# Will this change to a Trainium2 kernel pass its check?

The kernel runs 3 model parts in a row (f5, fnetb, gmlpl) on the 8 cores of one Trainium2 chip. It is written with Tile and Bass and kept as a source tree under src/, which a build step joins into one file. The check builds it, runs it in the instruction-level simulator with the race detector on, and compares the outputs with a reference. The source before the change passes.

## The change

~~~diff
--- a/src/f5/attention.py
+++ b/src/f5/attention.py
@@ -1,5 +1,6 @@
 from concourse import mybir
-from src.f5.config import E, KT, SCALE, T
+from src.common.warm import warm
+from src.f5.config import E, KT, SCALE, T, WARM_TOP
 ALU, ACTF, AX = mybir.AluOpType, mybir.ActivationFunctionType, mybir.AxisListType
 HALF = T // 2
 UNITS = 4
@@ -72,6 +73,7 @@
     ahead = iter([(n, i) for n in range(UNITS) for i in range(3)] + [None] * AHEAD)
     for _ in range(AHEAD):
         at.maximum(*next(ahead))
+        warm(nc, arena, consts, 4, WARM_TOP)
     q, v = late(nc, arena, s, b)
     for n in range(UNITS):
         at.row(n)
--- a/src/f5/config.py
+++ b/src/f5/config.py
@@ -5,5 +5,6 @@
 EPS = 1e-6
 SCALE = 0.125
 PER_CORE = D // CORES
-WARM_MOD, WARM_ROPE, WARM_MIX, WARM_NORM, WARM_END = 60, 12, 14, 16, 0
+WARM_MOD, WARM_ROPE, WARM_MIX, WARM_NORM, WARM_END = 60, 16, 30, 16, 12
+WARM_TOP = 3
 
--- a/src/fnetb/config.py
+++ b/src/fnetb/config.py
@@ -3,5 +3,5 @@
 KD, KF, SLOTS = D // 128, HALF_FF // 128, T // MINE
 EPS = 1e-6
 HALF_D = D // 2
-WARM_NORM, WARM_END = 14, (66, 66)
+WARM_NORM, WARM_END = 15, (74, 74)
 
--- a/src/fnetb/plan.py
+++ b/src/fnetb/plan.py
@@ -11,7 +11,7 @@
         self.up = [Cols(arena, region, f"fn_up{i}", [128, KD, HALF_FF], 2) for i, region in enumerate((first, second))]
         self.down = [Rows(arena, region, f"fn_down{i}", [128, KF, D], 2) for i, region in enumerate((first, second))]
         lay(Region(zones["f5"][0], 4096), ct_rows=([128, 2, SLOTS * 128], BF16), ct_turn=([128, 2, SLOTS, 128], BF16))
-        lay(Region(*zones["proj"]), rows=([1, 5 * D], BF16), ga=([128, D], BF16), gb=([128, D], BF16), bb=([128, D], BF16))
+        lay(Region(*zones["proj"]), rows=([128, 5 * D], BF16), ga=([128, D], BF16), gb=([128, D], BF16), bb=([128, D], BF16))
         lay(Region(*zones["act"]), x0=([128, SLOTS, D], BF16), uT=([128, KD, 2 * MINE], BF16), z=([128, D], F32), zn=([128, D], BF16),
             xT=([128, KD, MINE], BF16), hT=([128, KF, MINE], BF16), part0=([128, HALF_D], BF16), part1=([128, HALF_D], BF16),
             recv0=([128, HALF_D], BF16), recv1=([128, HALF_D], BF16), res=([128, D], F32))
--- a/src/fnetb/tables.py
+++ b/src/fnetb/tables.py
@@ -1,14 +1,15 @@
-def turn(nc, arena, s, f, consts, bank):
+def permute(nc, s, f):
     rows = f.ct_rows[:, :, :].rearrange("t w (a c u p) -> t w a u c p", a=2, c=8, u=2)
     for j in range(4):
         dst = f.ct_turn[:, :, j, :].rearrange("t w (c p) -> t w c p", c=8)
-        last = s.up("pool", nc.gpsimd.tensor_copy(dst, rows[:, :, 1 - j // 2, j % 2, :, :]))
-    s.wait(nc.tensor, last)
+        s.up("pool", nc.gpsimd.tensor_copy(dst, rows[:, :, 1 - j // 2, j % 2, :, :]))
+    s.keep(f.ct_rows[:, :, :], f.ct_turn[:, :, :, :], by="pool")
+def turn(nc, arena, s, f, consts, bank):
     for part in range(2):
         out = arena.bank16(bank + part, 512)
         for j in range(4):
             ins = nc.tensor.transpose(out[:, j * 128 : (j + 1) * 128], f.ct_turn[:, part, j, :], consts.eye)
         s.wait(nc.scalar, s.up("pe", ins))
         s.up("act", nc.scalar.mul(f.ct[:, :, part, :], out.rearrange("p (j t) -> p j t", j=4), (1.0, -1.0)[part]))
-    s.keep(f.ct_rows[:, :, :], f.ct_turn[:, :, :, :], f.ct[:, :, :, :], consts.all[:, :], *arena.banks(bank, bank + 1), by="pe act pool")
+    s.keep(f.ct_turn[:, :, :, :], f.ct[:, :, :, :], consts.all[:, :], *arena.banks(bank, bank + 1), by="pe act")
 
--- a/src/fnetb/vectors.py
+++ b/src/fnetb/vectors.py
@@ -2,7 +2,7 @@
 ROWS = ("g_a", "b_a", "b_down", "g_b", "b_b")
 def load(f, ins, i):
     names = [f"fnetb_b_m{i}down" if r == "b_down" else f"fnetb_{r}{i}" for r in ROWS]
-    return [(f.rows[:, n * D : (n + 1) * D], ins[name].unsqueeze(0)) for n, name in enumerate(names)]
+    return [(f.rows[0:1, n * D : (n + 1) * D], ins[name].unsqueeze(0)) for n, name in enumerate(names)]
 def spread(nc, arena, s, f, consts):
     read = []
     for n, (dst, parts) in enumerate(((f.ga, (0,)), (f.bab, (1, 2)), (f.gb, (3,)), (f.bb, (4,)))):
@@ -12,7 +12,7 @@
         for h in range(2):
             for part in parts:
                 at = part * D + h * HALF_D
-                last = nc.tensor.matmul(arena.bank(pair + h, HALF_D), consts.ones[0:1, :], f.rows[:, at : at + HALF_D], start=part == parts[0], stop=part == parts[-1])
+                last = nc.tensor.matmul(arena.bank(pair + h, HALF_D), consts.ones[:, :], f.rows[:, at : at + HALF_D], start=part == parts[0], stop=part == parts[-1])
         s.wait(nc.scalar, s.up("pe", last))
         src = arena.psum[pair // 2][:, :].rearrange("p (h c) -> p h c", h=2)[:, :, 0:HALF_D]
         read.append(s.up("act", nc.scalar.copy(dst[:, :].rearrange("p (h c) -> p h c", h=2), src), dst[:, :]))
--- a/src/schedule.py
+++ b/src/schedule.py
@@ -92,14 +92,16 @@
             stream.hold()
             stream.load(b.w_down.loads(ins["f5_w_down"]) + weights[0][0:1])
             scatter_columns(cc, b.mixR, b.mixT)
-        with sections.open("tables", "pe act pool") as s:
-            tables.turn(nc, arena, s, f, consts, 6)
+        with sections.open("permute", "pool") as s:
+            tables.permute(nc, s, f)
         keep_warm(nc, arena, sections, consts, 4, WARM_MIX)
         with open_to(tc, f.x0[:, :, :], f.xp[64:, :], sems=2) as cc:
             with sections.open("tail", "pe act dve pool") as s:
                 tail.run(nc, arena, s, b, consts, cols, stream)
+            nc.gpsimd.memset(f.rows[:, :], 0.0)
             stream.together(vectors.load(f, ins, 0))
             with sections.open("vectors0", "pe act") as s:
+                tables.turn(nc, arena, s, f, consts, 6)
                 vectors.spread(nc, arena, s, f, consts)
             keep_warm(nc, arena, sections, consts, 4, WARM_END)
             to_sibling(tc, cc, [(f.xp[64:, :], b.y[0:64, :])], 1)
@@ -117,6 +119,9 @@
             with open_to(tc, f.recv0[:, :], f.recv1[:, :], sems=2, tied=False) as cc:
                 with sections.open(f"fnet{i}", "pe act dve pool") as s:
                     fnet.run(nc, arena, s, f, cols, consts, i, stream)
+                if i == 0:
+                    with sections.open("vectors1", "pe act") as s:
+                        vectors.spread(nc, arena, s, f, consts)
                 keep_warm(nc, arena, sections, consts, 2, FN_WARM_END[i])
                 for h in range(2):
                     to_sibling(tc, cc, [(f.recv[h][0:64, :], f.part[h][64:, :]), (f.recv[h][64:, :], f.part[h][0:64, :])], h)
@@ -127,8 +132,6 @@
                     share_tokens(cc, f.x1, f.nx16[0:64, :])
                 with sections.open("residual", "pool") as s:
                     norm2.residual(nc, s, f)
-                with sections.open("vectors1", "pe act") as s:
-                    vectors.spread(nc, arena, s, f, consts)
                 stream.hold()
                 stream.load(weights[1][1:])
                 stored_by_first(tc, blocks_of(outs[0][:, 0:768], b.y0, 3) + blocks_of(outs[0][:, 768:], b.y0_rest, 3))
~~~

## Review

The diff moves the table turn, adds a memset of f.rows, and moves the vectors1 section in src/schedule.py. Which sections, streams and collectives stand in lines 1 to 80 of src/schedule.py before the change?

~~~text
$ cat -n src/schedule.py | sed -n '1,80p'
1	from concourse import bass, mybir
2	from src.common.arena import F32, Arena, Region
3	from src.common.columns import Columns
4	from src.common.consts import Consts
5	from src.common.exchange import gather_columns, gather_halves, open_to, scatter_columns, scatter_rows, share_tokens, stored_by_first, to_first, to_sibling
6	from src.common.section import Sections
7	from src.common.stream import Stream, chunks
8	from src.common.warm import keep_warm
9	from src.f5 import attention, front, modulate, project, tail
10	from src.f5.config import BLOCK, D, WARM_END, WARM_MIX, WARM_MOD
11	from src.f5.plan import Buffers
12	from src.fnetb import layer as fnet
13	from src.fnetb import loads, norm2, tables, vectors
14	from src.fnetb.config import WARM_END as FN_WARM_END
15	from src.fnetb.plan import Buffers as FnetBuffers
16	from src.gmlpl import gate, total
17	from src.gmlpl import norm as gm_norm
18	from src.gmlpl import project as gm_project
19	from src.gmlpl import tables as gm_tables
20	from src.gmlpl.config import MINE, WARM_PARTS
21	from src.gmlpl.plan import Buffers as GmlpBuffers
22	ORDERED = (mybir.EngineType.PE, mybir.EngineType.Activation, mybir.EngineType.DVE, mybir.EngineType.Pool, mybir.EngineType.SP)
23	K = 1024
24	ZONES = dict(ffn=(0, 64 * K), fnet=(64 * K, 54 * K), proj=(118 * K, 16 * K), front=(134 * K, 49 * K), f5=(183 * K, 15 * K + 512), small=(198 * K + 512, 512), const=(199 * K, 5 * K), ct=(204 * K, 2 * K), act=(158 * K, 25 * K))
25	def first_loads(nc, stream, b, early, cols, consts, ins):
26	    x = [(dst, chunks(ins["f5_x"][256 * (2 - i) : 256 * (3 - i), :])) for i, dst in enumerate(b.x.all())]
27	    cs = [(b.cs[:, i, 2 * a : 2 * a + 2, :], chunks(ins["f5_" + n][256 * (2 - a) : 256 * (3 - a), :])) for i, n in enumerate(("cos", "sin")) for a in range(3)]
28	    names = [("b_q", "f5_b_q"), ("b_k", "f5_b_k")] + [(f"{v}_a{i}", f"fnetb_{v}_a{i}") for i in (0, 1) for v in "gb"] + [("g_g", "gmlpl_g_a0"), ("g_b", "gmlpl_b_a0")]
29	    names += [("b_up", "f5_b_up"), ("b_up0", "fnetb_b_m0up"), ("b_up1", "fnetb_b_m1up")]
30	    stream.load([*consts.early(nc), x[0], x[1]])
31	    stream.together([early.load("cond", ins["f5_cond"][0, :]), early.load("b_mod", ins["f5_b_mod"])], nc.scalar)
32	    stream.together(cs)
33	    stream.together([cols.load(name, ins[src]) for name, src in names], nc.scalar)
34	    w_mod = b.w_mod.loads(ins["f5_w_mod"])
35	    stream.load([w_mod[0], x[2], w_mod[1]])
36	    stream.load([(dst[:, :, :], chunks(ins["f5_w_" + n])) for n, dst in (("q", b.wq), ("k", b.wk), ("v", b.wv))])
37	    stream.load([(b.bv[:, :], ins["f5_b_v"].partition_broadcast(128)), *consts.late(nc)])
38	def own_rows(b, ins, me):
39	    return [(b.x_own[BLOCK * i : BLOCK * (i + 1), :], ins["f5_x"][bass.ds(me * BLOCK + 256 * (2 - i), BLOCK), :]) for i in range(3)]
40	def blocks_of(out, rows, n):
41	    return [(out[256 * (n - 1 - k) : 256 * (n - k), :].rearrange("(c i) d -> i c d", i=BLOCK), rows[BLOCK * k : BLOCK * (k + 1), :, :]) for k in range(n)]
42	def gmlp_loads(stream, g, own, ins, me):
43	    w = ins["gmlpl_w_in0"]
44	    for row in (g.bv, g.bpos, g.bout):
45	        stream.tc.nc.gpsimd.memset(row[:, :], 0.0)
46	    wp = ins["gmlpl_w_pos0"].rearrange("(c u q) t -> u c q t", c=8, u=2)
47	    bp = ins["gmlpl_b_pos0"].rearrange("(c u q) o -> o u c q", c=8, u=2)
48	    stream.together([(g.wp_rows[:, u, :], wp[u]) for u in range(2)])
49	    stream.load([(g.w_v[:, :, :], chunks(w[:, bass.ds(me * MINE + 3072, MINE)])), (g.w_u[:, :, :], chunks(w[:, bass.ds(me * MINE, MINE)]))])
50	    stream.load([(g.bv[0:1, :], ins["gmlpl_b_in0"][bass.ds(me * MINE + 3072, MINE)].unsqueeze(0))])
51	    stream.load([own.load("b_u", ins["gmlpl_b_in0"][bass.ds(me * MINE, MINE)])])
52	    stream.load([(dst[:, :], ins["gmlpl_" + n].partition_broadcast(128)) for n, dst in (("g_s0", g.gs), ("b_s0", g.bs))])
53	    stream.together([(g.bpos[0:1, u * 128 : (u + 1) * 128], bp[:, u]) for u in range(2)])
54	    stream.load([(g.w_out[:, :, :], chunks(ins["gmlpl_w_out0"])), (g.bout[0:1, :], ins["gmlpl_b_out0"].unsqueeze(0))])
55	def run(tc, ins, outs):
56	    nc = tc.nc
57	    ins = {k: v[(slice(None),) * len(v.shape)] for k, v in ins.items()}
58	    outs = [v[:, :] for v in outs]
59	    arena = Arena(nc, 206 * K)
60	    const = Region(*ZONES["const"])
61	    consts = Consts(arena, const)
62	    early = Columns(arena, const, "early", [("cond", 8), ("b_mod", 6)])
63	    parts = [("b_q", 1), ("b_k", 1)] + [(f"{v}_a{i}", 6) for i in (0, 1) for v in "gb"]
64	    cols = Columns(arena, const, "vectors", parts + [("g_g", 8), ("g_b", 8), ("b_up", 16), ("b_up0", 12), ("b_up1", 12)])
65	    own = Columns(arena, const, "own", [("b_u", 3)])
66	    b = Buffers(arena, ZONES)
67	    f = FnetBuffers(arena, ZONES)
68	    g = GmlpBuffers(arena, ZONES, 36 * K)
69	    sections, stream = Sections(tc), Stream(tc)
70	    scratch = nc.dram_tensor("gate_rows", [48, 128], F32)
71	    weights = [loads.weights(f, ins, i) for i in range(2)]
72	    with tc.manual_schedule(engines=set(ORDERED)):
73	        first_loads(nc, stream, b, early, cols, consts, ins)
74	        with open_to(tc, b.mod[:, :, :]) as cc:
75	            with sections.open("front", "pe act dve pool") as s:
76	                front.run(nc, arena, s, b, consts, early, cols)
77	            gather_columns(cc, b.mod, b.mod_own)
78	            keep_warm(nc, arena, sections, consts, 7, WARM_MOD, cols=128, at=384)
79	        with open_to(tc, b.mixR[:, :, :]) as cc:
80	            stream.hold()
~~~

Lines 1 to 80 showed the zones, the manual_schedule over five engines and the first loads, but not the changed region. What follows in src/schedule.py from line 80, and what stands between the tables, tail, vectors0, fnet, norm2 and vectors1 sections?

~~~text
$ cat -n src/schedule.py | sed -n '80,159p'
80	            stream.hold()
81	            stream.load(b.w_o.loads(ins["f5_w_o"]) + b.w_up.loads(ins["f5_w_up"]))
82	            with sections.open("project", "pe act dve pool") as s:
83	                project.run(nc, arena, s, b, cols, consts, stream)
84	            nc.gpsimd.memset(b.rows[:, :], 0.0)
85	            stream.together([(b.rows[0:1, n * D : (n + 1) * D], ins[w].unsqueeze(0)) for n, w in enumerate(("f5_b_o", "f5_b_down"))])
86	            modulate.gates(nc, b, scratch)
87	            me = nc.sync.partition_id()
88	            stream.together(own_rows(b, ins, me))
89	            with sections.open("attention", "pe act dve pool") as s:
90	                attention.attend(nc, arena, b, consts, s, project.late)
91	            stream.together(loads.token_tables(f, ins, me, 2 * (me // 2) + (me + 1) % 2))
92	            stream.hold()
93	            stream.load(b.w_down.loads(ins["f5_w_down"]) + weights[0][0:1])
94	            scatter_columns(cc, b.mixR, b.mixT)
95	        with sections.open("tables", "pe act pool") as s:
96	            tables.turn(nc, arena, s, f, consts, 6)
97	        keep_warm(nc, arena, sections, consts, 4, WARM_MIX)
98	        with open_to(tc, f.x0[:, :, :], f.xp[64:, :], sems=2) as cc:
99	            with sections.open("tail", "pe act dve pool") as s:
100	                tail.run(nc, arena, s, b, consts, cols, stream)
101	            stream.together(vectors.load(f, ins, 0))
102	            with sections.open("vectors0", "pe act") as s:
103	                vectors.spread(nc, arena, s, f, consts)
104	            keep_warm(nc, arena, sections, consts, 4, WARM_END)
105	            to_sibling(tc, cc, [(f.xp[64:, :], b.y[0:64, :])], 1)
106	            share_tokens(cc, f.x0, b.y[0:64, :], block=True)
107	        nc.vector.tensor_copy(f.xp[0:64, :], b.y[0:64, :])
108	        with open_to(tc, b.y0[:, :, :], b.y0_rest[:, :, :], sems=2) as cc:
109	            to_first(tc, cc, lambda r: b.y0[:, r, :], b.y[:, :])
110	            to_first(tc, cc, lambda r: b.y0_rest[:, r, :], b.y_rest[:, :], 1)
111	        stream.together(vectors.load(f, ins, 1))
112	        stream.hold()
113	        stream.load(weights[0][1:])
114	        stream.hold(2)
115	        stream.load(weights[1][0:1])
116	        for i in range(2):
117	            with open_to(tc, f.recv0[:, :], f.recv1[:, :], sems=2, tied=False) as cc:
118	                with sections.open(f"fnet{i}", "pe act dve pool") as s:
119	                    fnet.run(nc, arena, s, f, cols, consts, i, stream)
120	                keep_warm(nc, arena, sections, consts, 2, FN_WARM_END[i])
121	                for h in range(2):
122	                    to_sibling(tc, cc, [(f.recv[h][0:64, :], f.part[h][64:, :]), (f.recv[h][64:, :], f.part[h][0:64, :])], h)
123	            if i == 0:
124	                with open_to(tc, f.x1[:, :, :]) as cc:
125	                    with sections.open("between", "dve pool") as s:
126	                        norm2.second_norm(nc, s, f, consts, 0, f.nx16[:, :], stream)
127	                    share_tokens(cc, f.x1, f.nx16[0:64, :])
128	                with sections.open("residual", "pool") as s:
129	                    norm2.residual(nc, s, f)
130	                with sections.open("vectors1", "pe act") as s:
131	                    vectors.spread(nc, arena, s, f, consts)
132	                stream.hold()
133	                stream.load(weights[1][1:])
134	                stored_by_first(tc, blocks_of(outs[0][:, 0:768], b.y0, 3) + blocks_of(outs[0][:, 768:], b.y0_rest, 3))
135	                stream.hold(2)
136	                gmlp_loads(stream, g, own, ins, me)
137	        with open_to(tc, g.xall[:, :, :], g.y1[:, :, :], sems=2) as cc:
138	            with sections.open("own", "dve pool") as s:
139	                gm_norm.own_rows(nc, s, g, consts, norm2.second_norm(nc, s, f, consts, 1, g.xcat[:, 0:768], stream))
140	            gather_halves(cc, g.xall, g.xn[:, :], block=True)
141	            to_first(tc, cc, lambda r: g.y1[:, r, :], g.xcat[0:64, 0:768], 1)
142	        with sections.open("wpos", "pe dve pool") as s:
143	            gm_tables.token_weights(nc, arena, s, g, own, consts, 7)
144	        with open_to(tc, g.vall[:, :, :]) as cc:
145	            with sections.open("project", "pe act dve") as s:
146	                gm_project.run(nc, arena, s, g, cols, own, consts)
147	            gather_columns(cc, g.vall, g.vst)
148	        with open_to(tc, g.recv0[:, :], g.recv1[:, :], sems=2) as cc:
149	            with sections.open("gate", "pe act dve pool") as s:
150	                gate.run(nc, arena, s, g, consts)
151	            keep_warm(nc, arena, sections, consts, 0, WARM_PARTS)
152	            for u in range(2):
153	                scatter_rows(cc, g.recv[u][:, :], g.part[u][:, :], u)
154	        with open_to(tc, g.y2[0][:, :], g.y2[1][:, :], sems=2) as cc:
155	            with sections.open("total", "pe act dve") as s:
156	                total.run(nc, arena, s, g, consts)
157	            stored_by_first(tc, blocks_of(outs[1], g.y1, 2))
158	            for u in range(2):
159	                to_first(tc, cc, lambda r: g.y2[u][16 * r : 16 * r + 16, :], g.y[u][:, :], u)
~~~

Lines 1 to 80 of the schedule showed that sections come from src/common/section.py. How do s.up, s.wait and s.keep count semaphores and order the engines there?

~~~text
$ cat -n src/common/section.py | sed -n '1,80p'
1	from contextlib import contextmanager
2	LINES = ("pe", "act", "dve", "pool", "dma")
3	class Section:
4	    def __init__(self, sems):
5	        self.sems, self.count, self.done, self.kept = sems, dict.fromkeys(sems, 0), {}, []
6	    def up(self, line, ins, *final):
7	        step = 16 if line == "dma" else 1
8	        self.count[line] += step
9	        ins.then_inc(self.sems[line], step)
10	        mark = (self.sems[line], self.count[line])
11	        if final:
12	            self.done.setdefault(mark, []).extend(final)
13	        return mark
14	    def wait(self, engine, *marks):
15	        for mark in marks:
16	            if mark is not None:
17	                engine.wait_ge(*mark)
18	    def keep(self, *tensors, by):
19	        self.kept.append((tensors, by))
20	    def close(self):
21	        for line, n in self.count.items():
22	            if n:
23	                self.done.setdefault((self.sems[line], n), [])
24	        for tensors, by in self.kept:
25	            for line in by.split():
26	                self.done[(self.sems[line], self.count[line])].extend(tensors)
27	class Sections:
28	    def __init__(self, tc):
29	        self.tc, self.turn = tc, dict.fromkeys(LINES, 0)
30	        self.sems = {line: [tc.alloc_semaphore(f"{line}_{i}") for i in range(2)] for line in LINES}
31	    @contextmanager
32	    def open(self, name, lines):
33	        sems = {}
34	        for line in lines.split():
35	            sems[line] = self.sems[line][self.turn[line] % 2]
36	            self.turn[line] += 1
37	        s = Section(sems)
38	        with self.tc.tile_critical(name=name, done=s.done):
39	            yield s
40	            s.close()
~~~

src/schedule.py lines 117 to 131 place vectors1 after between and residual. Hazards so far: vectors1 may overwrite ga, bab, gb, bb before layer 0 reads them; bytes under rows; the two semaphores per line. Which of these tensors does src/fnetb/norm2.py read?

~~~text
$ cat -n src/fnetb/norm2.py | sed -n '1,60p'
1	from concourse import mybir
2	from src.common.norm import Norm
3	from src.fnetb.config import EPS, HALF_D
4	ALU = mybir.AluOpType
5	def second_norm(nc, s, f, consts, i, out16, stream):
6	    norm = Norm(nc, s, EPS, f.stats2[:, :, :], f.mv2[:, :], f.rstd2[:, :], consts.minus_half[:, :])
7	    for h in range(2):
8	        at = slice(h * HALF_D, (h + 1) * HALF_D)
9	        s.wait(nc.vector, s.up("dve", nc.vector.tensor_tensor(f.z[:, at], f.z[:, at], f.recv[h][:, :], ALU.add)))
10	        norm.part(h, f.z[:, at])
11	        if h == 1:
12	            stream.step(nc.vector)
13	    norm.finish()
14	    s.wait(nc.vector, norm.ready)
15	    for h in range(2):
16	        at = slice(h * HALF_D, (h + 1) * HALF_D)
17	        s.wait(nc.vector, s.up("dve", nc.vector.scalar_tensor_tensor(f.z[:, at], f.z[:, at], f.mv2[:, 0:1], f.gb[:, at], ALU.subtract, ALU.mult)))
18	        last = s.up("dve", nc.vector.scalar_tensor_tensor(out16[:, at], f.z[:, at], f.rstd2[:, :], f.bb[:, at], ALU.mult, ALU.add), *((out16,) if i == 0 else ()))
19	    s.keep(f.recv[0][:, :], f.recv[1][:, :], f.stats2[:, :, :], f.mv2[:, :], f.rstd2[:, :], consts.minus_half[:, :], f.z[:, :], f.gb[:, :], f.bb[:, :], by="dve pool")
20	    return last
21	def residual(nc, s, f):
22	    s.wait(nc.gpsimd, s.up("pool", nc.gpsimd.tensor_scalar(f.x2[:, :], f.z[:, :], f.rstd2[:, :], None, ALU.mult)))
23	    s.up("pool", nc.gpsimd.tensor_tensor(f.x2[:, :], f.x2[:, :], f.bb[:, :], ALU.add), f.x2[:, :])
24	    s.keep(f.z[:, :], f.rstd2[:, :], f.bb[:, :], by="pool")
~~~

Section.up counts from zero in each section and Sections alternates two semaphores per line, so each added section shifts the turns. In src/fnetb/layer.py, by which engines are ga, bab, gb or bb kept within the fnet section?

~~~text
$ cat -n src/fnetb/layer.py | sed -n '1,80p'
1	from src.common.norm import Norm
2	from src.common.warm import warm
3	from src.fnetb import ffn, mix, norm1
4	from src.fnetb.config import EPS, WARM_NORM
5	def run(nc, arena, s, f, cols, consts, i, stream):
6	    x, x_own = f.x[i], (f.xp, f.x2)[i]
7	    norm = Norm(nc, s, EPS, f.stats[:, :, :], f.mv[:, :], f.rstd[:, :], consts.minus_half[:, :])
8	    turned = mix.over_tokens(nc, arena, s, f, x, stream)
9	    read = mix.over_features(nc, arena, s, f, x_own, turned, norm)
10	    warm(nc, arena, consts, 2, WARM_NORM)
11	    marks, res = norm1.first_norm(nc, arena, s, f, cols, consts, i, norm)
12	    hidden = ffn.up(nc, arena, s, f, cols, i, marks)
13	    ffn.down(nc, arena, s, f, i, hidden, read, res)
14	    s.keep(x[:, :, :], f.ct[:, :, :, :], f.uT[:, :, :], f.cosd[:, :, :], f.sind[:, :, :], x_own[:, :], f.xT[:, :, :], *f.up[i].all(), *f.down[i].all(),
15	           f.hT[:, :, :], cols.cols[:, :], consts.all[:, :], *arena.banks(*range(8)), by="pe act dve")
16	    s.keep(f.z[:, :], f.zn[:, :], f.res[:, :], f.stats[:, :, :], f.mv[:, :], f.rstd[:, :], f.nbias[:, :], f.ga[:, :], f.bab[:, :],
17	           consts.minus_half[:, :], by="act dve pool")
~~~

layer.py line 16 keeps f.ga and f.bab by act, dve and pool, and norm2.py keeps f.gb and f.bb by dve and pool. The diff shows spread with rows read whole on 128 partitions and with consts.ones whole. What are the remaining lines of src/fnetb/vectors.py, which banks does spread use, and what does its keep name?

~~~text
$ cat -n src/fnetb/vectors.py | sed -n '1,40p'
1	from src.fnetb.config import D, HALF_D
2	ROWS = ("g_a", "b_a", "b_down", "g_b", "b_b")
3	def load(f, ins, i):
4	    names = [f"fnetb_b_m{i}down" if r == "b_down" else f"fnetb_{r}{i}" for r in ROWS]
5	    return [(f.rows[:, n * D : (n + 1) * D], ins[name].unsqueeze(0)) for n, name in enumerate(names)]
6	def spread(nc, arena, s, f, consts):
7	    read = []
8	    for n, (dst, parts) in enumerate(((f.ga, (0,)), (f.bab, (1, 2)), (f.gb, (3,)), (f.bb, (4,)))):
9	        pair = 2 + 2 * (n % 2)
10	        if n >= 2:
11	            s.wait(nc.tensor, read[n - 2])
12	        for h in range(2):
13	            for part in parts:
14	                at = part * D + h * HALF_D
15	                last = nc.tensor.matmul(arena.bank(pair + h, HALF_D), consts.ones[0:1, :], f.rows[:, at : at + HALF_D], start=part == parts[0], stop=part == parts[-1])
16	        s.wait(nc.scalar, s.up("pe", last))
17	        src = arena.psum[pair // 2][:, :].rearrange("p (h c) -> p h c", h=2)[:, :, 0:HALF_D]
18	        read.append(s.up("act", nc.scalar.copy(dst[:, :].rearrange("p (h c) -> p h c", h=2), src), dst[:, :]))
19	    s.keep(f.rows[:, :], consts.ones[:, :], *arena.banks(2, 4), by="pe act")
~~~

How does src/common/arena.py compute the bytes of a shape whose first dimension is 1 or 128, and how does it define bank, banks and bank16?

~~~text
$ cat -n src/common/arena.py | sed -n '1,60p'
1	from concourse import mybir
2	F32, BF16 = mybir.dt.float32, mybir.dt.bfloat16
3	BANK = 512
4	def nbytes(shape, dtype):
5	    n = 4 if dtype == F32 else 2
6	    for s in shape[1:]:
7	        n *= s
8	    return (n + 31) // 32 * 32
9	class Region:
10	    def __init__(self, at, size):
11	        self.at, self.end, self.next = at, at + size, at
12	    def take(self, shape, dtype):
13	        at = self.next
14	        self.next += nbytes(shape, dtype)
15	        assert self.next <= self.end, f"region overflows by {self.next - self.end} bytes"
16	        return at
17	class Arena:
18	    def __init__(self, nc, size):
19	        self.nc = nc
20	        block = nc.alloc_sbuf_tensor("arena", [128, size], mybir.dt.uint8)
21	        self.base, self.size = nc.lookup_mloc(block).addr, size
22	        self.psum = [nc.alloc_psum_tensor(f"banks{i}", [128, 2 * BANK], F32) for i in range(4)]
23	    def place(self, name, at, shape, dtype=BF16):
24	        assert 0 <= at and at + nbytes(shape, dtype) <= self.size, (name, at)
25	        return self.nc.alloc_sbuf_tensor_at(name, list(shape), dtype, offset=self.base + at)
26	    def bank(self, b, cols=BANK, rows=128, at=0):
27	        at += (b % 2) * BANK
28	        return self.psum[b // 2][:rows, at : at + cols]
29	    def bank16(self, b, cols=2 * BANK, rows=128, at=0):
30	        at += (b % 2) * 2 * BANK
31	        return self.psum[b // 2][:, :].bitcast(BF16)[:rows, at : at + cols]
32	    def banks(self, *numbers):
33	        return [self.psum[i][:, :] for i in sorted({b // 2 for b in numbers})]
~~~

The diff makes spread multiply consts.ones whole by rows whole. What shape and values do consts.ones, consts.all and consts.eye have in src/common/consts.py, and who writes them?

~~~text
$ cat -n src/common/consts.py | sed -n '1,50p'
1	import numpy as np
2	from concourse import mybir
3	from src.common.arena import BF16, F32
4	WIDTH = 400
5	def tables():
6	    eye = np.eye(128, dtype=np.float32)
7	    swap = np.zeros((128, 128), np.float32)
8	    even = np.arange(0, 128, 2)
9	    swap[even + 1, even] = -1.0
10	    swap[even, even + 1] = 1.0
11	    lower = np.tril(np.ones((128, 128), np.float32))
12	    stack = np.tile(np.eye(16, dtype=np.float32), (8, 1))
13	    return np.concatenate([eye, swap, lower, stack], axis=1)
14	def order():
15	    p = np.arange(128)
16	    token = 32 * (p // 16) + p % 16
17	    return np.stack([token, token + 16], axis=1).astype(np.float32), np.arange(256, dtype=np.float32)
18	class Consts:
19	    def __init__(self, arena, region):
20	        at = region.take
21	        self.raw = arena.place("eye32", at([128, 128], F32), [128, 128], F32)
22	        self.raw_rest = arena.place("tables32", at([128, WIDTH - 128], F32), [128, WIDTH - 128], F32)
23	        self.all = arena.place("tables", at([128, WIDTH], BF16), [128, WIDTH], BF16)
24	        self.ones = arena.place("ones", at([128, 128], BF16), [128, 128], BF16)
25	        self.order = arena.place("order", at([128, 2], F32), [128, 2], F32)
26	        self.index = arena.place("index", at([128, 256], F32), [128, 256], F32)
27	        self.minus_half = arena.place("minus_half", at([128, 1], F32), [128, 1], F32)
28	        self.eye = self.all[:, 0:128]
29	        self.swap = self.all[:, 128:256]
30	        self.lower = self.all[:, 256:384]
31	        self.stack = self.all[:, 384:400]
32	        self.eye32 = self.raw[:, :]
33	    def early(self, nc):
34	        eye, self.rest = nc.inline_tensor(tables()[:, :128].copy(), name="eye_f32"), nc.inline_tensor(tables()[:, 128:].copy(), name="tables_f32")
35	        return [(self.raw[:, :], eye[:, :])]
36	    def late(self, nc):
37	        token, index = (nc.inline_tensor(x, name=n) for x, n in zip(order(), ("order_f32", "index_f32")))
38	        return [(self.raw_rest[:, :], self.rest[:, :]), (self.order[:, :], token[:, :]), (self.index[:, :], index[:].partition_broadcast(128))]
39	    def fill(self, nc, s):
40	        self.ready = s.up("dve", nc.vector.tensor_copy(self.eye, self.raw[:, :]))
41	        self.filled = s.up("pool", nc.gpsimd.memset(self.minus_half[:, :], -0.5))
42	        s.up("pool", nc.gpsimd.memset(self.ones[:, :], 1.0))
43	        s.keep(self.ones[:, :], self.minus_half[:, :], by="pe dve pool")
44	    def fill_rest(self, nc, s):
45	        s.up("dve", nc.vector.tensor_copy(self.all[:, 128:], self.raw_rest[:, :]))
46	        s.keep(self.raw[:, :], self.raw_rest[:, :], self.all[:, :], by="pe dve")
~~~

norm2.py lines 17, 18 and 23 read f.gb and f.bb, layer 0 calls included, while moved vectors1 rewrites both first; arena.nbytes ignores the first dimension, and consts.ones is 128 by 128. The section code showed two semaphores per line and counts that restart at zero in each section, with tile_critical taking the done map. Which docs lines describe done and tile_critical?

~~~text
$ grep -rnE 'tile_critical|done=' docs
(library or docs, not printed)
~~~

The grep pointed to docs/trainium-docs/programming-models/02-tile.md lines 118 to 160: counts run from the entry of each section, and a left-out placed tensor makes Tile keep drains with a warning. What do lines 116 to 172 say about done marks and semaphores shared by sections?

~~~text
$ cat -n docs/trainium-docs/programming-models/02-tile.md | sed -n '116,172p'
(library or docs, not printed)
~~~

Line 153 answers part of it: for a section with done=, Tile holds later code that depends on what the body did with a listed tile until that tile's value is reached. spread lists gb and bb, so between and residual read what vectors1 wrote. What remains is whether g_b0 and b_b0 differ from g_b1 and b_b1. Does reference.py show how the two layers use and draw these inputs?

~~~text
$ cat -n reference.py | sed -n '1,80p'
1	"""3 layers in a row; each one after the first takes a block of the output before it, and every output is returned.
2	1. One F5-TTS DiT layer on 768 positions.
3	2. FNet-base on 512 positions.
4	3. gMLP-large (text) on 256 positions.
5	"""
6	import jax
7	import jax.numpy as jnp
8	kernel_name = 'stack_f5_fnetb_gmlpl'
9	
10	def _draw(key, shape, scale, shift):
11	    return (shift + scale * jax.random.normal(key, shape, jnp.float32)).astype(jnp.bfloat16)
12	
13	def _angles(first, count, width, base):
14	    steps = base ** (-jnp.arange(0, width, 2, dtype=jnp.float32) / width)
15	    return jnp.arange(first, first + count, dtype=jnp.float32)[:, None] * steps[None, :]
16	
17	def setup_inputs():
18	    ks = jax.random.split(jax.random.key(0), 47)
19	    return {'f5_x': _draw(ks[0], (768, 1024), 1.0, 0.0), 'f5_cond': _draw(ks[1], (1, 1024), 1.0, 0.0), 'f5_w_mod': _draw(ks[2], (1024, 6144), 0.015625, 0.0), 'f5_b_mod': _draw(ks[3], (6144,), 0.1, 0.0), 'f5_w_q': _draw(ks[4], (1024, 1024), 0.040625, 0.0), 'f5_b_q': _draw(ks[5], (1024,), 0.1, 0.0), 'f5_w_k': _draw(ks[6], (1024, 1024), 0.040625, 0.0), 'f5_b_k': _draw(ks[7], (1024,), 0.1, 0.0), 'f5_w_v': _draw(ks[8], (1024, 1024), 0.03125, 0.0), 'f5_b_v': _draw(ks[9], (1024,), 0.1, 0.0), 'f5_w_o': _draw(ks[10], (1024, 1024), 0.0625, 0.0), 'f5_b_o': _draw(ks[11], (1024,), 0.1, 0.0), 'f5_w_up': _draw(ks[12], (1024, 2048), 0.03125, 0.0), 'f5_b_up': _draw(ks[13], (2048,), 0.1, 0.0), 'f5_w_down': _draw(ks[14], (2048, 1024), 0.022097, 0.0), 'f5_b_down': _draw(ks[15], (1024,), 0.1, 0.0), 'f5_cos': jnp.cos(_angles(0, 768, 64, 10000.0)).astype(jnp.bfloat16), 'f5_sin': jnp.sin(_angles(0, 768, 64, 
20	
21	def _ln(v, gain, bias, eps):
22	    c = v - jnp.mean(v, axis=-1, keepdims=True)
23	    return c * jax.lax.rsqrt(jnp.mean(c * c, axis=-1, keepdims=True) + eps) * gain + bias
24	
25	def _turn_f5(v, cos, sin):
26	    n = cos.shape[-1]
27	    even, odd, rest = (v[..., 0:2 * n:2].copy(), v[..., 1:2 * n:2].copy(), v[..., 2 * n:].copy())
28	    both = jnp.stack([even * cos - odd * sin, odd * cos + even * sin], axis=-1)
29	    return jnp.concatenate([both.reshape(*v.shape[:-1], 2 * n), rest], axis=-1)
30	
31	def _f5(x, cond, w_mod, b_mod, w_q, b_q, w_k, b_k, w_v, b_v, w_o, b_o, w_up, b_up, w_down, b_down, cos, sin):
32	    x, cond, w_mod, b_mod, w_q, b_q, w_k, b_k, w_v, b_v, w_o, b_o, w_up, b_up, w_down, b_down, cos, sin = (a.astype(jnp.float32) for a in (x, cond, w_mod, b_mod, w_q, b_q, w_k, b_k, w_v, b_v, w_o, b_o, w_up, b_up, w_down, b_down, cos, sin))
33	    mod = (jax.nn.silu(cond) @ w_mod + b_mod).reshape(6, 1024)
34	    h = _ln(x, 1.0 + mod[1], mod[0], 1e-06)
35	    q = (h @ w_q + b_q).reshape(768, 16, 1, 64)
36	    k = (h @ w_k + b_k).reshape(768, 16, 64)
37	    val = (h @ w_v + b_v).reshape(768, 16, 64)
38	    q = _turn_f5(q, cos[:, None, None, :], sin[:, None, None, :])
39	    k = _turn_f5(k, cos[:, None, :], sin[:, None, :])
40	    s = jnp.einsum('tkge,rke->kgtr', q, k) * 0.125
41	    mix = jnp.einsum('kgtr,rke->tkge', jax.nn.softmax(s, axis=-1), val).reshape(768, 1024)
42	    att = mix @ w_o + b_o
43	    x = x + mod[2] * att
44	    h = _ln(x, 1.0 + mod[4], mod[3], 1e-06)
45	    pre = h @ w_up + b_up
46	    hid = jax.nn.gelu(pre, approximate=True)
47	    ff = hid @ w_down + b_down
48	    x = x + mod[5] * ff
49	    return x.astype(jnp.bfloat16)
50	
51	def _fnetb(x, g_a0, b_a0, w_m0up, b_m0up, w_m0down, b_m0down, g_b0, b_b0, g_a1, b_a1, w_m1up, b_m1up, w_m1down, b_m1down, g_b1, b_b1, cos_t, sin_t, cos_d, sin_d):
52	    x, g_a0, b_a0, w_m0up, b_m0up, w_m0down, b_m0down, g_b0, b_b0, g_a1, b_a1, w_m1up, b_m1up, w_m1down, b_m1down, g_b1, b_b1, cos_t, sin_t, cos_d, sin_d = (a.astype(jnp.float32) for a in (x, g_a0, b_a0, w_m0up, b_m0up, w_m0down, b_m0down, g_b0, b_b0, g_a1, b_a1, w_m1up, b_m1up, w_m1down, b_m1down, g_b1, b_b1, cos_t, sin_t, cos_d, sin_d))
53	    y = cos_t @ (x @ cos_d) - sin_t @ (x @ sin_d)
54	    x = _ln(x + y, g_a0, b_a0, 1e-06)
55	    pre = x @ w_m0up + b_m0up
56	    hid = jax.nn.gelu(pre, approximate=True)
57	    y = hid @ w_m0down + b_m0down
58	    x = _ln(x + y, g_b0, b_b0, 1e-06)
59	    y = cos_t @ (x @ cos_d) - sin_t @ (x @ sin_d)
60	    x = _ln(x + y, g_a1, b_a1, 1e-06)
61	    pre = x @ w_m1up + b_m1up
62	    hid = jax.nn.gelu(pre, approximate=True)
63	    y = hid @ w_m1down + b_m1down
64	    x = _ln(x + y, g_b1, b_b1, 1e-06)
65	    return x.astype(jnp.bfloat16)
66	
67	def _gmlpl(x, g_a0, b_a0, w_in0, b_in0, g_s0, b_s0, w_pos0, b_pos0, w_out0, b_out0):
68	    x, g_a0, b_a0, w_in0, b_in0, g_s0, b_s0, w_pos0, b_pos0, w_out0, b_out0 = (a.astype(jnp.float32) for a in (x, g_a0, b_a0, w_in0, b_in0, g_s0, b_s0, w_pos0, b_pos0, w_out0, b_out0))
69	    h = _ln(x, g_a0, b_a0, 1e-05)
70	    both = jax.nn.gelu(h @ w_in0 + b_in0, approximate=True)
71	    side = _ln(both[:, 3072:], g_s0, b_s0, 1e-05)
72	    side = jnp.tril(w_pos0) @ side + b_pos0
73	    x = x + both[:, :3072] * side @ w_out0 + b_out0
74	    return x.astype(jnp.bfloat16)
75	
76	def reference(f5_x, f5_cond, f5_w_mod, f5_b_mod, f5_w_q, f5_b_q, f5_w_k, f5_b_k, f5_w_v, f5_b_v, f5_w_o, f5_b_o, f5_w_up, f5_b_up, f5_w_down, f5_b_down, f5_cos, f5_sin, fnetb_g_a0, fnetb_b_a0, fnetb_w_m0up, fnetb_b_m0up, fnetb_w_m0down, fnetb_b_m0down, fnetb_g_b0, fnetb_b_b0, fnetb_g_a1, fnetb_b_a1, fnetb_w_m1up, fnetb_b_m1up, fnetb_w_m1down, fnetb_b_m1down, fnetb_g_b1, fnetb_b_b1, fnetb_cos_t, fnetb_sin_t, fnetb_cos_d, fnetb_sin_d, gmlpl_g_a0, gmlpl_b_a0, gmlpl_w_in0, gmlpl_b_in0, gmlpl_g_s0, gmlpl_b_s0, gmlpl_w_pos0, gmlpl_b_pos0, gmlpl_w_out0, gmlpl_b_out0):
77	    y0 = _f5(f5_x, f5_cond, f5_w_mod, f5_b_mod, f5_w_q, f5_b_q, f5_w_k, f5_b_k, f5_w_v, f5_b_v, f5_w_o, f5_b_o, f5_w_up, f5_b_up, f5_w_down, f5_b_down, f5_cos, f5_sin)
78	    y1 = _fnetb(y0[256:, :768], fnetb_g_a0, fnetb_b_a0, fnetb_w_m0up, fnetb_b_m0up, fnetb_w_m0down, fnetb_b_m0down, fnetb_g_b0, fnetb_b_b0, fnetb_g_a1, fnetb_b_a1, fnetb_w_m1up, fnetb_b_m1up, fnetb_w_m1down, fnetb_b_m1down, fnetb_g_b1, fnetb_b_b1, fnetb_cos_t, fnetb_sin_t, fnetb_cos_d, fnetb_sin_d)
79	    y2 = _gmlpl(jnp.concatenate([y1[256:, :], y1[256:, :256]], axis=1), gmlpl_g_a0, gmlpl_b_a0, gmlpl_w_in0, gmlpl_b_in0, gmlpl_g_s0, gmlpl_b_s0, gmlpl_w_pos0, gmlpl_b_pos0, gmlpl_w_out0, gmlpl_b_out0)
80	    return (y0, y1, y2)
~~~

layer.py line 11 calls first_norm within the fnet section. Where does src/fnetb/norm1.py read f.ga and f.bab of layer 0 before vectors1 overwrites them?

~~~text
$ cat -n src/fnetb/norm1.py | sed -n '1,30p'
1	from concourse import mybir
2	from src.fnetb.config import HALF_D, KD, MINE
3	ALU, ACTF = mybir.AluOpType, mybir.ActivationFunctionType
4	def first_norm(nc, arena, s, f, cols, consts, i, norm):
5	    norm.finish()
6	    norm.bias(f.nbias[:, :])
7	    lo, hi = slice(0, HALF_D), slice(HALF_D, 2 * HALF_D)
8	    scaled = (norm.by_dve(f.zn[:, lo], f.z[:, lo]), norm.by_act(f.zn[:, hi], f.z[:, hi], f.nbias[:, :]))
9	    marks = []
10	    for h in range(2):
11	        s.wait(nc.tensor, scaled[h])
12	        out = arena.bank16(h, 3 * MINE)
13	        for c in range(3):
14	            k = 3 * h + c
15	            last = nc.tensor.transpose(out[:, c * MINE : (c + 1) * MINE], f.zn[:, k * 128 : (k + 1) * 128], consts.eye)
16	        turned = s.up("pe", last)
17	        for c in range(3):
18	            k, src = 3 * h + c, out[:, c * MINE : (c + 1) * MINE]
19	            g, b = cols.col(f"g_a{i}", k), cols.col(f"b_a{i}", k)
20	            if h == 0:
21	                s.wait(nc.vector, turned)
22	                marks.append(s.up("dve", nc.vector.tensor_scalar(f.xT[:, k, :], src, g, b, ALU.mult, ALU.add)))
23	            else:
24	                s.wait(nc.scalar, turned)
25	                marks.append(s.up("act", nc.scalar.activation(f.xT[:, k, :], src, ACTF.Identity, bias=b, scale=g)))
26	    s.wait(nc.gpsimd, *scaled)
27	    s.wait(nc.gpsimd, s.up("pool", nc.gpsimd.tensor_tensor(f.res[:, :], f.zn[:, :], f.ga[:, :], ALU.mult)))
28	    return marks, s.up("pool", nc.gpsimd.tensor_tensor(f.res[:, :], f.res[:, :], f.bab[:, :], ALU.add))
~~~

reference.py lines 53 to 64 use g_b0 and b_b0 in the first layer and g_b1 and b_b1 in the second; norm1.py lines 27 and 28 read ga and bab inside fnet0. The draw of these vectors was cut off, so that they differ is likely.

## Verdict

1. The change moves vectors1 from behind residual to directly behind fnet0. vectors.py lines 8 to 18 rewrite ga, bab, gb and bb from rows, which schedule line 111 has filled with layer 1 vectors.
2. ga and bab are safe: norm1.py lines 27 and 28 read them inside fnet0, and layer.py line 16 keeps them until then.
3. gb and bb are not: norm2.py lines 17, 18 and 23 read them for layer 0 in between and residual, schedule lines 125 to 129. Before, both sections preceded vectors1. Now Tile (02-tile.md line 153) makes these later readers wait for vectors1, which lists gb and bb in done=, so there is no race, only layer 1 gain and bias. reference.py line 58 demands g_b0 and b_b0. The draw of the values was not seen; distinct values are likely. This risk weighs most and likely fires.
4. Permute and turn: ct_turn is kept by pool. Banks 6 and 7 differ from spread's 2 to 5.
5. rows: nbytes ignores the first dimension; the memset zeros 128 partitions, and ones is 128 by 128.
6. Added sections: counts run from entry, and an increment of a listed semaphore is held until the count of the previous section on it is complete (02-tile.md line 157). The collective's internals remain unread; a block there is unlikely.

Forecast: wrong values.

## The check

~~~text
tile_stack_f5_fnetb_gmlpl.py: 40 modules, 1350 lines
Relative error of output 0 in the simulator: 2.444e-03
Relative error of output 1 in the simulator: 1.349e-01
Relative error of output 2 in the simulator: 1.446e-01
E   AssertionError: relative error 1.349070e-01 > 2e-2 in output 1
E   assert 0.1349070320453798 < 0.02
1 failed
~~~

## Finding the cause

The run showed output 0 at 2.444e-03 and output 1 at 1.349e-01, over the limit of 2e-2, so layer 1 vectors in the second norm of layer 0 fit. Spare bytes in proj behind bb could hold a second gb and bb. Which tensors of src/gmlpl lie in the proj zone?

~~~text
$ grep -rnE 'zones\[|Region\(|rest\(' src
src/gmlpl/plan.py:8:        lay(Region(behind, zones["ffn"][0] + zones["ffn"][1] - behind), w_v=([128, KD, MINE], BF16), w_u=([128, KD, MINE], BF16), w_out=([128, KF, D], BF16),
src/gmlpl/plan.py:11:        lay(Region(*zones["act"]), hT=([128, KD, T], BF16), v=([128, KT, MINE], BF16), vn=([128, KT, MINE], BF16), uT=([128, KF, T], BF16),
src/gmlpl/plan.py:13:        lay(Region(*zones["fnet"]), xcat=([128, D], BF16), xn=([ROWS, D], BF16), xall=([128, KT, D], BF16), recv0=([128, D], BF16), recv1=([128, D], BF16),
src/schedule.py:60:    const = Region(*ZONES["const"])
src/common/consts.py:44:    def fill_rest(self, nc, s):
src/fnetb/plan.py:9:        first, second = Region(*zones["fnet"]), Region(*zones["ffn"])
src/fnetb/plan.py:13:        lay(Region(zones["f5"][0], 4096), ct_rows=([128, 2, SLOTS * 128], BF16), ct_turn=([128, 2, SLOTS, 128], BF16))
src/fnetb/plan.py:14:        lay(Region(*zones["proj"]), rows=([128, 5 * D], BF16), ga=([128, D], BF16), gb=([128, D], BF16), bb=([128, D], BF16))
src/fnetb/plan.py:15:        lay(Region(*zones["act"]), x0=([128, SLOTS, D], BF16), uT=([128, KD, 2 * MINE], BF16), z=([128, D], F32), zn=([128, D], BF16),
src/fnetb/plan.py:18:        lay(Region(*zones["front"]), _y0=([128, 2 * HALF_FF], BF16), x2=([128, D], F32), bab=([128, D], F32), _free=([128, D], F32),
src/fnetb/plan.py:20:        lay(Region(*zones["small"]), stats=([128, 2, 6], F32), mv=([128, 2], F32), rstd=([128, 1], F32), nbias=([128, 1], F32),
src/fnetb/plan.py:22:        self.ct = arena.place("fn_ct", zones["ct"][0], [128, SLOTS, 2, MINE], BF16)
src/f5/front.py:36:    consts.fill_rest(nc, s)
src/f5/plan.py:9:        def rest(region):
src/f5/plan.py:10:            return Region(region.next, region.end - region.next)
src/f5/plan.py:11:        region = Region(*zones["ffn"])
src/f5/plan.py:14:        self.w_o = Rows(arena, Region(*zones["proj"]), "f5_w_o", [128, KD, D], 2)
src/f5/plan.py:15:        front = Region(*zones["front"])
src/f5/plan.py:17:        region = rest(front)
src/f5/plan.py:20:        lay(rest(front), qraw=([128, T], BF16), kraw=([128, T], BF16), rot=([128, T], BF16), rot2=([128, T], BF16),
src/f5/plan.py:24:        lay(rest(front), hidT=([128, KF, OWN], BF16), y=([OWN, 768], BF16), y_rest=([OWN, 256], BF16))
src/f5/plan.py:25:        lay(Region(*zones["front"]), rows=([128, 2 * D], BF16), x1=([OWN, D], F32), xn1=([OWN, D], BF16), h2T=([128, KD, OWN], BF16))
src/f5/plan.py:26:        lay(Region(*zones["f5"]), y0=([OWN, 8, 768], BF16))
src/f5/plan.py:27:        lay(Region(*zones["front"]), y0_rest=([OWN, 8, 256], BF16))
src/f5/plan.py:28:        lay(Region(zones["fnet"][0] + 4096, 3072), cos2=([128, KT, 128], BF16), sin2=([128, KT, 128], BF16))
src/f5/plan.py:29:        lay(Region(*zones["f5"]), cs=([128, 2, KT, 32], BF16), cosT=([128, T], BF16), sinT=([128, T], BF16), bv=([128, 128], BF16),
~~~

The grep of src for zones and regions gave no line of src/gmlpl that names proj; a placement in another form could still exist. Which lines of src call second_norm, residual or spread, or name the constants D and HALF_D of src/fnetb/config.py?

~~~text
$ grep -rnE 'second_norm|residual\(|spread\(|\bD, |HALF_D\b.*=|\bgb\b|\bbb\b' src
src/gmlpl/config.py:1:T, D, FF = 256, 1024, 3072
src/gmlpl/plan.py:2:from src.gmlpl.config import D, KD, KF, KT, MINE, ROWS, T
src/schedule.py:10:from src.f5.config import BLOCK, D, WARM_END, WARM_MIX, WARM_MOD
src/schedule.py:28:    names = [("b_q", "f5_b_q"), ("b_k", "f5_b_k")] + [(f"{v}_a{i}", f"fnetb_{v}_a{i}") for i in (0, 1) for v in "gb"] + [("g_g", "gmlpl_g_a0"), ("g_b", "gmlpl_b_a0")]
src/schedule.py:63:    parts = [("b_q", 1), ("b_k", 1)] + [(f"{v}_a{i}", 6) for i in (0, 1) for v in "gb"]
src/schedule.py:105:                vectors.spread(nc, arena, s, f, consts)
src/schedule.py:124:                        vectors.spread(nc, arena, s, f, consts)
src/schedule.py:131:                        norm2.second_norm(nc, s, f, consts, 0, f.nx16[:, :], stream)
src/schedule.py:134:                    norm2.residual(nc, s, f)
src/schedule.py:142:                gm_norm.own_rows(nc, s, g, consts, norm2.second_norm(nc, s, f, consts, 1, g.xcat[:, 0:768], stream))
src/fnetb/config.py:1:T, D, FF, LAYERS = 512, 768, 3072, 2
src/fnetb/config.py:5:HALF_D = D // 2
src/fnetb/norm2.py:5:def second_norm(nc, s, f, consts, i, out16, stream):
src/fnetb/norm2.py:17:        s.wait(nc.vector, s.up("dve", nc.vector.scalar_tensor_tensor(f.z[:, at], f.z[:, at], f.mv2[:, 0:1], f.gb[:, at], ALU.subtract, ALU.mult)))
src/fnetb/norm2.py:18:        last = s.up("dve", nc.vector.scalar_tensor_tensor(out16[:, at], f.z[:, at], f.rstd2[:, :], f.bb[:, at], ALU.mult, ALU.add), *((out16,) if i == 0 else ()))
src/fnetb/norm2.py:19:    s.keep(f.recv[0][:, :], f.recv[1][:, :], f.stats2[:, :, :], f.mv2[:, :], f.rstd2[:, :], consts.minus_half[:, :], f.z[:, :], f.gb[:, :], f.bb[:, :], by="dve pool")
src/fnetb/norm2.py:21:def residual(nc, s, f):
src/fnetb/norm2.py:23:    s.up("pool", nc.gpsimd.tensor_tensor(f.x2[:, :], f.x2[:, :], f.bb[:, :], ALU.add), f.x2[:, :])
src/fnetb/norm2.py:24:    s.keep(f.z[:, :], f.rstd2[:, :], f.bb[:, :], by="pool")
src/fnetb/plan.py:3:from src.fnetb.config import D, HALF_D, HALF_FF, KD, KF, MINE, SLOTS
src/fnetb/plan.py:14:        lay(Region(*zones["proj"]), rows=([128, 5 * D], BF16), ga=([128, D], BF16), gb=([128, D], BF16), bb=([128, D], BF16))
src/fnetb/plan.py:16:            xT=([128, KD, MINE], BF16), hT=([128, KF, MINE], BF16), part0=([128, HALF_D], BF16), part1=([128, HALF_D], BF16),
src/fnetb/plan.py:17:            recv0=([128, HALF_D], BF16), recv1=([128, HALF_D], BF16), res=([128, D], F32))
src/fnetb/vectors.py:1:from src.fnetb.config import D, HALF_D
src/fnetb/vectors.py:6:def spread(nc, arena, s, f, consts):
src/fnetb/vectors.py:8:    for n, (dst, parts) in enumerate(((f.ga, (0,)), (f.bab, (1, 2)), (f.gb, (3,)), (f.bb, (4,)))):
src/fnetb/vectors.py:15:                last = nc.tensor.matmul(arena.bank(pair + h, HALF_D), consts.ones[:, :], f.rows[:, at : at + HALF_D], start=part == parts[0], stop=part == parts[-1])
src/f5/config.py:1:T, D, FF, HEADS, E = 768, 1024, 2048, 16, 64
src/f5/tail.py:7:    marks = norm2.second_norm(nc, arena, s, b, consts, norm, ready)
src/f5/norm2.py:5:def second_norm(nc, arena, s, b, consts, norm, ready):
src/f5/front.py:15:    spread = rope.spread(nc, s, b)
src/f5/rope.py:9:def spread(nc, s, b):
src/f5/plan.py:3:from src.f5.config import D, E, FF, KD, KF, KT, OWN, T
src/f5/ffn.py:2:from src.f5.config import D, KD, KF, OWN
src/f5/oproj.py:3:from src.f5.config import D, KD, OWN, WARM_NORM
~~~

The run was judged on the changed source, and check.log now holds its output. Does check.log, from its first line on, name any warning or a second fault beside the error of outputs 1 and 2?

~~~text
$ cat -n check.log | sed -n '1,60p'
1	INFO:   [tile-sched] seeded slot tags at schedule_block entry: 0
2	INFO: coresim phase load the stock activation tables: 0.73s wall, 0.39s cpu in this process
3	INFO: coresim shared blob: 0.05GiB/core x 8 cores = 0.39GiB (poisoned at alloc) less 0.25GiB of inputs used in place; top mems: gmlpl_w_in0=0.01GiB, f5_w_up=0.00GiB, f5_w_down=0.00GiB, fnetb_w_m1up=0.00GiB, fnetb_w_m1down=0.00GiB, fnetb_w_m0up=0.00GiB, fnetb_w_m0down=0.00GiB, f5_w_o=0.00GiB; the run needs 0.2GiB (extra 0.0GiB), 0.2GiB fits
4	INFO: coresim phase allocate and poison shared mems (82 mems): 0.06s wall, 0.31s cpu in this process
5	INFO: forking 8 workers one after another
6	Worker: 1, cores: [0]
7	Worker: 2, cores: [1]
8	Worker: 3, cores: [2]
9	Worker: 4, cores: [3]
10	Worker: 5, cores: [4]
11	Worker: 6, cores: [5]
12	Worker: 7, cores: [6]
13	Worker: 8, cores: [7]
14	INFO: coresim phase fork 8 workers: 0.27s wall, 0.27s cpu in this process
15	INFO: coresim phase copy 0.1 GB of inputs into 8 cores (0.3 GB used in place): 0.02s wall, 0.03s cpu in this process
16	INFO: coresim phase workers simulate: 1.57s wall, 0.01s cpu in this process
17	INFO: coresim workers (min-max): CoreSim init 0.04-0.06s, waited at start gate 0.00-0.20s, simulated 1.48-1.51s
28	E   AssertionError: relative error 1.349070e-01 > 2e-2 in output 1
29	E   assert 0.1349070320453798 < 0.02
31	INFO     concourse:_compat.py:1108   [tile-sched] seeded slot tags at schedule_block entry: 0
32	INFO     concourse:_compat.py:1108 coresim phase load the stock activation tables: 0.73s wall, 0.39s cpu in this process
33	INFO     concourse:_compat.py:1108 coresim shared blob: 0.05GiB/core x 8 cores = 0.39GiB (poisoned at alloc) less 0.25GiB of inputs used in place; top mems: gmlpl_w_in0=0.01GiB, f5_w_up=0.00GiB, f5_w_down=0.00GiB, fnetb_w_m1up=0.00GiB, fnetb_w_m1down=0.00GiB, fnetb_w_m0up=0.00GiB, fnetb_w_m0down=0.00GiB, f5_w_o=0.00GiB; the run needs 0.2GiB (extra 0.0GiB), 0.2GiB fits
34	INFO     concourse:_compat.py:1108 coresim phase allocate and poison shared mems (82 mems): 0.06s wall, 0.31s cpu in this process
35	INFO     concourse.worker_tree:worker_tree.py:479 forking 8 workers one after another
36	INFO     concourse:_compat.py:1108 coresim phase fork 8 workers: 0.27s wall, 0.27s cpu in this process
37	INFO     concourse:_compat.py:1108 coresim phase copy 0.1 GB of inputs into 8 cores (0.3 GB used in place): 0.02s wall, 0.03s cpu in this process
38	INFO     concourse:_compat.py:1108 coresim phase workers simulate: 1.57s wall, 0.01s cpu in this process
39	INFO     concourse:_compat.py:1108 coresim workers (min-max): CoreSim init 0.04-0.06s, waited at start gate 0.00-0.20s, simulated 1.48-1.51s
~~~

The printed lines of check.log repeat the error of output 1 and name no second fault. The grep over src gave no gmlpl placement in proj, and the readers of gb and bb are norm2.py lines 17, 18 and 23. Does a second pair gb1 and bb1 for layer 1, placed behind bb in proj, bring outputs 1 and 2 below 2e-2 while vectors1 stays behind fnet0?

The message names output 1 with relative error 1.349e-01 against 2e-2; output 0 is right. The change set the fault off by opening vectors1 directly behind fnet0, now lines 122 to 124 of src/schedule.py. vectors.spread there rewrites f.gb and f.bb (vectors.py line 8) from rows that already hold layer 1 vectors. Afterwards between (norm2.second_norm with i 0, lines 17 and 18 of norm2.py) and residual (line 23) read f.gb and f.bb for layer 0. Tile orders these reads after the write, so nothing races: layer 0 is normed with g_b1 and b_b1. The cure is a pair per layer. proj holds 16384 bytes per partition; rows takes 5*768*2 = 7680, and five vectors of 768*2 = 1536 take 7680, in sum 15360.

~~~diff
--- a/src/fnetb/norm2.py
+++ b/src/fnetb/norm2.py
@@ -14,9 +14,9 @@
     s.wait(nc.vector, norm.ready)
     for h in range(2):
         at = slice(h * HALF_D, (h + 1) * HALF_D)
-        s.wait(nc.vector, s.up("dve", nc.vector.scalar_tensor_tensor(f.z[:, at], f.z[:, at], f.mv2[:, 0:1], f.gb[:, at], ALU.subtract, ALU.mult)))
-        last = s.up("dve", nc.vector.scalar_tensor_tensor(out16[:, at], f.z[:, at], f.rstd2[:, :], f.bb[:, at], ALU.mult, ALU.add), *((out16,) if i == 0 else ()))
-    s.keep(f.recv[0][:, :], f.recv[1][:, :], f.stats2[:, :, :], f.mv2[:, :], f.rstd2[:, :], consts.minus_half[:, :], f.z[:, :], f.gb[:, :], f.bb[:, :], by="dve pool")
+        s.wait(nc.vector, s.up("dve", nc.vector.scalar_tensor_tensor(f.z[:, at], f.z[:, at], f.mv2[:, 0:1], f.gain[i][:, at], ALU.subtract, ALU.mult)))
+        last = s.up("dve", nc.vector.scalar_tensor_tensor(out16[:, at], f.z[:, at], f.rstd2[:, :], f.bias[i][:, at], ALU.mult, ALU.add), *((out16,) if i == 0 else ()))
+    s.keep(f.recv[0][:, :], f.recv[1][:, :], f.stats2[:, :, :], f.mv2[:, :], f.rstd2[:, :], consts.minus_half[:, :], f.z[:, :], f.gain[i][:, :], f.bias[i][:, :], by="dve pool")
     return last
 def residual(nc, s, f):
     s.wait(nc.gpsimd, s.up("pool", nc.gpsimd.tensor_scalar(f.x2[:, :], f.z[:, :], f.rstd2[:, :], None, ALU.mult)))
--- a/src/fnetb/plan.py
+++ b/src/fnetb/plan.py
@@ -11,7 +11,8 @@
         self.up = [Cols(arena, region, f"fn_up{i}", [128, KD, HALF_FF], 2) for i, region in enumerate((first, second))]
         self.down = [Rows(arena, region, f"fn_down{i}", [128, KF, D], 2) for i, region in enumerate((first, second))]
         lay(Region(zones["f5"][0], 4096), ct_rows=([128, 2, SLOTS * 128], BF16), ct_turn=([128, 2, SLOTS, 128], BF16))
-        lay(Region(*zones["proj"]), rows=([128, 5 * D], BF16), ga=([128, D], BF16), gb=([128, D], BF16), bb=([128, D], BF16))
+        lay(Region(*zones["proj"]), rows=([128, 5 * D], BF16), ga=([128, D], BF16), gb=([128, D], BF16), bb=([128, D], BF16), gb1=([128, D], BF16), bb1=([128, D], BF16))
+        self.gain, self.bias = (self.gb, self.gb1), (self.bb, self.bb1)
         lay(Region(*zones["act"]), x0=([128, SLOTS, D], BF16), uT=([128, KD, 2 * MINE], BF16), z=([128, D], F32), zn=([128, D], BF16),
             xT=([128, KD, MINE], BF16), hT=([128, KF, MINE], BF16), part0=([128, HALF_D], BF16), part1=([128, HALF_D], BF16),
             recv0=([128, HALF_D], BF16), recv1=([128, HALF_D], BF16), res=([128, D], F32))
--- a/src/fnetb/vectors.py
+++ b/src/fnetb/vectors.py
@@ -3,9 +3,9 @@
 def load(f, ins, i):
     names = [f"fnetb_b_m{i}down" if r == "b_down" else f"fnetb_{r}{i}" for r in ROWS]
     return [(f.rows[0:1, n * D : (n + 1) * D], ins[name].unsqueeze(0)) for n, name in enumerate(names)]
-def spread(nc, arena, s, f, consts):
+def spread(nc, arena, s, f, consts, i):
     read = []
-    for n, (dst, parts) in enumerate(((f.ga, (0,)), (f.bab, (1, 2)), (f.gb, (3,)), (f.bb, (4,)))):
+    for n, (dst, parts) in enumerate(((f.ga, (0,)), (f.bab, (1, 2)), (f.gain[i], (3,)), (f.bias[i], (4,)))):
         pair = 2 + 2 * (n % 2)
         if n >= 2:
             s.wait(nc.tensor, read[n - 2])
--- a/src/schedule.py
+++ b/src/schedule.py
@@ -102,7 +102,7 @@
             stream.together(vectors.load(f, ins, 0))
             with sections.open("vectors0", "pe act") as s:
                 tables.turn(nc, arena, s, f, consts, 6)
-                vectors.spread(nc, arena, s, f, consts)
+                vectors.spread(nc, arena, s, f, consts, 0)
             keep_warm(nc, arena, sections, consts, 4, WARM_END)
             to_sibling(tc, cc, [(f.xp[64:, :], b.y[0:64, :])], 1)
             share_tokens(cc, f.x0, b.y[0:64, :], block=True)
@@ -121,7 +121,7 @@
                     fnet.run(nc, arena, s, f, cols, consts, i, stream)
                 if i == 0:
                     with sections.open("vectors1", "pe act") as s:
-                        vectors.spread(nc, arena, s, f, consts)
+                        vectors.spread(nc, arena, s, f, consts, 1)
                 keep_warm(nc, arena, sections, consts, 2, FN_WARM_END[i])
                 for h in range(2):
                     to_sibling(tc, cc, [(f.recv[h][0:64, :], f.part[h][64:, :]), (f.recv[h][64:, :], f.part[h][0:64, :])], h)
~~~

The build likely accepts the two added tensors, and the check likely passes: output 0 stays at 2.444e-03, and outputs 1 and 2 fall below 2e-2, because second_norm and residual of layer 0 read gb and bb, which vectors1 no longer writes. A race or a refusal from the added tensors is unlikely.

~~~text
tile_stack_f5_fnetb_gmlpl.py: 40 modules, 1351 lines
Relative error of output 0 in the simulator: 2.444e-03
Relative error of output 1 in the simulator: 4.543e-03
Relative error of output 2 in the simulator: 6.082e-03
1 passed
~~~

The fix was run again with one part left out at a time (lines of the changed kernel):
- src/fnetb/norm2.py:17: needed; without it: E   AssertionError: relative error 1.916409e-01 > 2e-2 in output 1
- src/fnetb/plan.py:14: needed; without it: E   AttributeError: 'fnetb_plan__Buffers' object has no attribute 'gain'
- src/fnetb/vectors.py:6: needed; without it: E   TypeError: fnetb_vectors__spread() takes 5 positional arguments but 6 were given
- src/fnetb/vectors.py:8: needed; without it: E   concourse.bass_interp.WorkerFailure: Worker process crashed during simulation: 5 (exit code 1), 6 (exit code 1)
- src/schedule.py:105: needed; without it: E   TypeError: fnetb_vectors__spread() missing 1 required positional argument: 'i'
- src/schedule.py:124: needed; without it: E   TypeError: fnetb_vectors__spread() missing 1 required positional argument: 'i'

## Why

The change opens vectors1 directly behind fnet0 in src/schedule.py, ahead of between and residual. There vectors.spread writes layer 1's vectors from f.rows into f.gb and f.bb, although second_norm in src/fnetb/norm2.py still has to read both for layer 0, and residual f.bb. The run reported no race, only relative error 1.349e-01 in output 1 and 1.446e-01 in output 2. With gb1 and bb1 added for layer 1 and vectors1 left in its early place, the check passed, at 4.543e-03 and 6.082e-03. The runs do not isolate the share of gb from that of bb, nor residual's read from second_norm's.

For this kernel, writing layer 1's second-norm gain and bias into tiles that layer 0 had yet to read failed; writing them after those reads, as the source before the change did, or into tiles of their own, held.

Read before the verdict: src/schedule.py:1-80, src/schedule.py:80-159, src/common/section.py:1-80, src/fnetb/norm2.py:1-60, src/fnetb/layer.py:1-80, src/fnetb/vectors.py:1-40, src/common/arena.py:1-60, src/common/consts.py:1-50, docs/trainium-docs/programming-models/02-tile.md:116-172, reference.py:1-80, src/fnetb/norm1.py:1-30.
